# Will this change to a Trainium2 kernel pass its check?

The kernel runs 3 model parts in a row (fnetb, mingru, cerebras) on the 8 cores of one Trainium2 chip. It is written with Tile and Bass and kept as a source tree under src/, which a build step joins into one file. The check builds it, runs it in the instruction-level simulator with the race detector on, and compares the outputs with a reference. The source before the change passes.

## The change

~~~diff
--- a/src/cerebras/intake.py
+++ b/src/cerebras/intake.py
@@ -1,12 +1,12 @@
 from concourse import mybir
 from src.common.flip import gained
-from src.common.tick import wait
+from src.common.tick import wait, waits
 from src.cerebras.config import BIAS, GAIN
 A, IDENTITY = mybir.AluOpType, mybir.ActivationFunctionType.Identity
-def normalize(core, arrived):
+def normalize(core):
     c, (x, rows, st) = core, core.names("row_in", "rows_in", "stat_in")
     for eng in (c.DVE, c.ACT):
-        wait(eng, c.pool, arrived)
+        waits(eng, [c.links.rows.now, c.links.stats.now])
     a = c.act.by(c.ACT.activation(rows[:, 512:768], x[:, 512:768], IDENTITY, bias=st[:, 3:4], scale=st[:, 2:3]))
     d = c.dve.by(c.DVE.tensor_scalar(rows[:, 0:512], x[:, 0:512], st[:, 0:1], st[:, 2:3], op0=A.subtract, op1=A.mult))
     for tick in (c.dve, c.act):
--- a/src/cerebras/weights.py
+++ b/src/cerebras/weights.py
@@ -35,6 +35,7 @@
     c, mem, counts = core, core.mem, []
     wait(c.PE, c.dve, d)
     wait(c.PE, c.act, a)
+    wait(c.DVE, *c.links.cast.now)
     mask = mem["quarter"][:].unsqueeze(1).broadcast_to([128, 2, 192])
     for half, bank in enumerate((c.bank[0], c.bank[3])):
         for s in (0, 1):
--- a/src/common/exchange.py
+++ b/src/common/exchange.py
@@ -71,15 +71,10 @@
         self.arms(lambda arm, rank: 0, lambda rank: self.core.POOL.nop().then_inc(tick.sem, 1) if rank < 2 else None, settle=False)
         tick.arrives(1)
         return tick.now
-    def fan_out(self, arrived, theirs, mine, await_=()):
-        G, transfer = self.core.POOL, self.transfer
-        def send(arm, rank):
-            to = range(rank, 8, 2) if rank < 2 else ()
-            return sum(transfer(arm, r, arrived, theirs, mine(rank), share_out) for r in to)
-        def landed(rank):
-            for tick in await_:
-                G.wait_ge(tick.sem, 8)
-        return self.arms(send, landed if await_ else None, settle=False)
+    def fan_out(self, arrived, theirs, mine):
+        to = lambda rank: range(rank, 8, 2) if rank < 2 else ()
+        self.arms(lambda arm, rank: sum(self.transfer(arm, r, arrived, theirs, mine(rank), share_out) for r in to(rank)))
+        arrived.arrives(8)
     def swap(self, arrived, theirs, mine):
         send = lambda arm, rank: sum(self.transfer(arm, r, arrived, theirs(rank % 2), mine(r)) for r in (rank, rank ^ 1))
         return self.arms(send, lambda rank: self.core.POOL.wait_ge(arrived.sem, 32))
--- a/src/common/norm.py
+++ b/src/common/norm.py
@@ -6,7 +6,7 @@
 IDENTITY, SQRT = mybir.ActivationFunctionType.Identity, mybir.ActivationFunctionType.Sqrt
 def halves(core):
     return [core.bank[h][:, 0:384] for h in (0, 1)]
-def stats(core, pieces, eps, centred, ready=(), keep=None, of="", quick=False):
+def stats(core, pieces, eps, centred, ready=(), keep=None, of="", quick=False, between=None):
     c, raw = core, core.mem["raw" + of]
     for i in (0, 1):
         if ready:
@@ -20,6 +20,8 @@
     if keep is not None:
         c.holds(c.act, keep)
         c.kept = a
+    if between:
+        between()
     wait(c.DVE, c.dve, v)
     c.holds(c.dve, raw)
     return aggregate(c, raw[:], eps, centred, of, quick)
--- a/src/plan.py
+++ b/src/plan.py
@@ -26,10 +26,11 @@
     first, y, o = [*up, *down, *keys(0, 2), *gates[:1]], sides[:3], sides[3:]
     rows = [lambda: wait(core.SP, *core.table[2].now), *tables, *early_rows, *(row for pair in zip(first, small) for row in pair), *first[len(small) :]]
     rows.insert(rows.index(down[3]), lambda: core.stream.keep(DEEP))
+    rows.insert(rows.index(up[2]), ("first sum sent",))
     deep, shallow = (lambda: core.stream.keep(DEEP)), (lambda: core.stream.keep(DEPTH))
     rows += [*gates[1:3], shallow, *gates[3:], *keys(2, 4), *y, *o, *keys(4, 7), deep, *early(0, 2), *keys(7, 10), *gated[:2], ("steps sent",)]
     rows += [*gated[2:], shallow, *keys(10, 12), ("third sum sent",), *keys(12, 14), *gated_down, deep, *early(2, 8), shallow, *keys(14, 16)]
     rows += [*heads[:3], *later(8, 9), ("block sent",), *heads[3:4], ("rows sent",), *heads[4:6], *later(9, 12), *heads[6:], *later(12, 16)]
-    rows += [*dense[:4], ("mix sent",), *dense[4:5], ("x sent",), *dense[5:]]
+    rows += [*dense[:4], ("mix sent",), *dense[4:7], ("x sent",), *dense[7:]]
     core.stream.list(rows)
 
--- a/src/schedule.py
+++ b/src/schedule.py
@@ -22,7 +22,8 @@
     with c.section("all layers"):
         fnet_layer(c)
         gates_part(c)
-        attention(c, hand_over(c, gated_part(c)))
+        hand_over(c, gated_part(c))
+        attention(c)
         dense_part(c)
     rows = lambda ap, h, g: ap.rearrange("(g h a b) d -> h a g (b d)", g=4, h=2, b=4)[h, :, g : g + 2]
     wide = lambda ap, g: ap.rearrange("g (a b) d -> a g (b d)", b=4)[:, g : g + 2]
@@ -58,6 +59,8 @@
         tokens.add(c, k)
     ready = tokens.evacuate(c)
     sums.send(c, 0, columns.product(c, 1, ready))
+    c.marks["first sum sent"] = c.sum_sent
+    c.stream.pump()
     columns.product(c, 0, ready)
     c.columns.build(0)
     preload(c, F.Sqrt)
@@ -72,9 +75,10 @@
     c.columns.build(1)
     gates.biases(c)
     down.product(c, 0, xt, hid[0])
-def turn_over(c, e, ready, eps, centred, xt, gain, bias=None, keep=None, idle=0, function=None):
+def turn_over(c, e, ready, eps, centred, xt, gain, bias=None, keep=None, idle=0, function=None, flips=""):
     pieces = norm.halves(c)
-    counted = norm.stats(c, pieces, eps, centred, ready, keep, quick=True)
+    counted = norm.stats(c, pieces, eps, centred, ready, keep, quick=True, between=lambda: c.keys.flip(flips[:1]))
+    c.keys.flip(flips[1:])
     warm(c, idle)
     if centred:
         d, a = norm.scale(c, pieces, centred, counted)
@@ -95,7 +99,6 @@
     c.keys.flip("a")
     warm(c, 26)
     flipped = flip(c, mem["xt1"], [(c.dve, norm.diagonal(c, counted))], mem["keep"], mem["diag"], mingru.GAIN)
-    c.keys.flip("dddd")
     ready = sums.share(c, 1, mem["xt1"], flipped)
     send_rows(c, 0, (0, 1), mem["keep"])
     c.holds(c.dve, mem["keep"])
@@ -110,9 +113,9 @@
     c.stream.pump()
     c.late = Late(c.ACT, c.rank_on_act)
     prepared = trail.prepare(c, sided)
-    c.keys.flip("aaaaaa")
+    c.keys.flip("aaaaaadd")
     received = carry.receive(c)
-    c.keys.flip("aaaaaaa")
+    c.keys.flip("aaaaaaaa")
     counts = trail.trail(c, carry.combine(c, received), prepared)
     c.stream.pump()
     product = lambda s: out.product(c, s, "go", 6, lambda f: (c.dve, counts[s, f]), "out_bias")
@@ -123,18 +126,18 @@
     product(0)
 def gated_part(c):
     mem = c.mem
-    c.keys.flip("adada")
+    c.keys.flip("ada")
     summed = sums.receive(c, 2)
     c.stream.pump()
     wait(c.ACT, *c.rows_sent)
-    ready = turn_over(c, 2, summed, mingru.EPS, False, mem["xt0"], mingru.MLP_GAIN, keep=mem["keep"], idle=16, function=F.Silu)
+    ready = turn_over(c, 2, summed, mingru.EPS, False, mem["xt0"], mingru.MLP_GAIN, keep=mem["keep"], idle=8, function=F.Silu, flips="aa")
     counts = gated.up(c, mem["xt0"], ready)
     preload(c, F.Sqrt)
     c.stream.pump()
     sums.send(c, 3, blocks.product(c, 0, counts), s=0)
     c.marks["block sent"] = c.links.pass_on(c.links.block_sent)
     c.stream.pump()
-    c.keys.flip("adadadadadadad")
+    c.keys.flip("adadadadadadada")
     return counts
 def hand_over(c, counts):
     summed = sums.receive(c, 3)
@@ -145,26 +148,26 @@
     wait(c.POOL, c.act, a)
     wait(c.POOL, c.dve, d)
     c.links.fan_out(c.links.rows, c.mem["row_in"][:], lambda h: rows[64 * h : 64 * h + 64])
-    c.marks["rows sent"] = c.links.pass_on(c.links.rows_sent)
-    c.stream.pump()
     counted = norm.stats(c, [rows[:, 0:384], rows[:, 384:768]], cerebras.EPS, True, [(c.act, a), (c.dve, d)], quick=True)
     wait(c.POOL, *counted[1])
-    stat, both = c.mem["stat"][:, 0:4], (c.links.rows, c.links.stats)
-    v = c.links.fan_out(c.links.stats, c.mem["stat_in"][:, 0:4], lambda h: stat[64 * h : 64 * h + 64], both)
+    stat = c.mem["stat"][:, 0:4]
+    c.links.fan_out(c.links.stats, c.mem["stat_in"][:, 0:4], lambda h: stat[64 * h : 64 * h + 64])
+    c.marks["rows sent"] = c.links.pass_on(c.links.rows_sent)
+    c.stream.pump()
     c.holds(c.pool, *c.names("rows", "row_in", "stat", "stat_in"))
     c.holds(c.dve, rows)
-    return v
 def residual(c):
     x_slice, row_in = c.mem["x_slice"], c.mem["row_in"]
+    wait(c.POOL, *c.links.rows.now)
     c.sliced = c.links.swap(c.links.slices, lambda h: x_slice[64 * h : 64 * h + 64, :], lambda r: row_in[:, 192 * (r % 4) : 192 * (r % 4) + 192])
     c.holds(c.pool, row_in, x_slice)
-def attention(c, arrived):
+def attention(c):
     mem = c.mem
     c.stream.pump()
     c.keys.flip("adad")
     assert c.keys.n == BANKS
     c.stream.pump()
-    normalized = intake.normalize(c, arrived)
+    normalized = intake.normalize(c)
     warm(c, 8)
     ready = intake.flip(c, normalized)
     warm(c, 6)
~~~

## Review

The diff drops the await_ argument of fan_out, the returned tick of hand_over and the old place of the rows_sent mark. Starting from those names in the diff: where in src/ are links.rows, links.stats, links.cast, fan_out, pass_on and rows_sent set and read, and who else waits on them?

~~~text
$ grep -rnE 'fan_out|pass_on|rows_sent|links\.|\bcast\b|block_sent|sum_sent' src
src/schedule.py:38:    v = c.links.to_root(c.links.root[i][parities[0]], lambda r: c.parts[i][r % 2][r // 2], t[:], [r for r in range(8) if r % 2 in parities])
src/schedule.py:39:    c.rows_sent = (c.pool, v)
src/schedule.py:51:    c.links.greet(c.table[5].now)
src/schedule.py:120:    c.marks["third sum sent"] = c.sum_sent
src/schedule.py:129:    wait(c.ACT, *c.rows_sent)
src/schedule.py:135:    c.marks["block sent"] = c.links.pass_on(c.links.block_sent)
src/schedule.py:144:    wait(c.POOL, *c.links.cast.now)
src/schedule.py:147:    c.links.fan_out(c.links.rows, c.mem["row_in"][:], lambda h: rows[64 * h : 64 * h + 64])
src/schedule.py:148:    c.marks["rows sent"] = c.links.pass_on(c.links.rows_sent)
src/schedule.py:152:    stat, both = c.mem["stat"][:, 0:4], (c.links.rows, c.links.stats)
src/schedule.py:153:    v = c.links.fan_out(c.links.stats, c.mem["stat_in"][:, 0:4], lambda h: stat[64 * h : 64 * h + 64], both)
src/schedule.py:159:    c.sliced = c.links.swap(c.links.slices, lambda h: x_slice[64 * h : 64 * h + 64, :], lambda r: row_in[:, 192 * (r % 4) : 192 * (r % 4) + 192])
src/common/sums.py:24:        wait(eng, *c.links.sent.now)
src/common/sums.py:28:    c.sum_sent = c.pool, c.links.to_pair(c.links.pair[e], c.links.sent, into[:], out[:])
src/common/sums.py:33:    wait(c.PE, *c.links.pair[e].now)
src/common/sums.py:43:    c.links.to_pair(c.links.shared[e], c.links.lent, xt[:, 1], xt[:, 0])
src/common/sums.py:45:    return [ready, [c.links.shared[e].now]]
src/common/flip.py:21:        wait(eng, *c.links.lent.now)
src/common/exchange.py:20:        self.sent, self.lent, self.cast, self.read = (tick(n) for n in ("sent", "lent", "cast", "read"))
src/common/exchange.py:26:        self.block_sent, self.rows_sent = tick("block_sent"), tick("rows_sent")
src/common/exchange.py:39:        c, G, read = self.core, self.core.POOL, read or self.cast
src/common/exchange.py:48:        G.remote_dma_broadcast_einops(theirs, mine, arrived.sem, self.cast.sem, rearrange="R p (S f) -> S p R f")
src/common/exchange.py:49:        self.cast.arrives(G.remote_dma_broadcast_local_sem_inc)
src/common/exchange.py:51:        wait(G, *self.cast.now)
src/common/exchange.py:70:    def pass_on(self, tick):
src/common/exchange.py:74:    def fan_out(self, arrived, theirs, mine, await_=()):
src/common/exchange.py:99:                c.POOL.nop().then_inc(self.block_sent.sem, 1)
src/common/exchange.py:100:                c.POOL.nop().then_inc(self.rows_sent.sem, 1)
src/mingru/blocks.py:25:    wait(c.DVE, *c.links.pair[4].now)
src/mingru/carry.py:26:    c.links.gather(c.links.ends, mem["steps_t"][:, 1, :], mem["step_t"][:], False, "R p f -> S (R p) f")
src/mingru/carry.py:34:    c.ACT.wait_ge(c.links.ends.sem, c.late.count)
src/cerebras/mix.py:28:    waits(c.POOL, [c.links.sent.now, c.links.lent.now])
src/cerebras/mix.py:29:    wait(c.POOL, *c.links.ends.now)
src/cerebras/mix.py:31:    c.links.gather(c.links.mix, mem["all_mix"][:], mem["mix_t"][:], settle=False, read=c.links.mix_sent)
src/cerebras/mix.py:32:    c.marks["mix sent"] = c.links.mix_sent.now
src/cerebras/widen.py:9:        wait(eng, *c.links.x.now)
src/cerebras/dense.py:48:    wait(c.POOL, *c.links.sent.now)
src/cerebras/dense.py:51:    c.links.deal(c.links.shares, c.mem["came"][:], out[:])
src/cerebras/dense.py:58:    wait(c.PE, *c.links.shares.now)
src/cerebras/finish.py:9:    c.links.to_root(c.links.root[2][0], lambda r: gather[:, 192 * r : 192 * r + 192], mem["y_own"][:])
(43 lines in all)
~~~

The grep answered: links.cast is waited at schedule.py:144 and exchange.py:51, it is raised by deal at exchange.py:48-49 and is the default read tick at exchange.py:39, and block_sent and rows_sent are raised at exchange.py:99-100. Following fan_out there: how do arms, transfer, gather and settle order the Pool queue?

~~~text
$ cat -n src/common/exchange.py | sed -n '1,80p'
1	from concourse.libnrt import PhysicalAddress
2	from concourse.replica_groups import get_dma_mask_from_physical, logical_to_physical_core_id
3	from src.common.tick import Tick, wait
4	ARMS = 128
5	def route(arm, rank):
6	    there = PhysicalAddress.from_phys(logical_to_physical_core_id(arm.logical - arm.logical % 8 + rank))
7	    return dict(pid=there.pnc, routing_id=there.rid, dma_engine_mask=get_dma_mask_from_physical(arm.pa.phys, there.phys))
8	def engines(to):
9	    return bin(to["dma_engine_mask"]).count("1")
10	def share_out(arm, rank):
11	    to, narrow = route(arm, rank), min(route(arm, r)["dma_engine_mask"] for r in range(8))
12	    if to["dma_engine_mask"] != narrow:
13	        to["dma_engine_mask"] &= ~narrow
14	    assert engines(to) == 8, to
15	    return to
16	class Links:
17	    def __init__(self, core):
18	        tick = lambda name: Tick(core.tc, name, fresh=True)
19	        self.core = core
20	        self.sent, self.lent, self.cast, self.read = (tick(n) for n in ("sent", "lent", "cast", "read"))
21	        self.pair, self.shared = ([tick(f"{n}{e}") for e in range(k)] for n, k in (("pair", 5), ("shared", 3)))
22	        self.ends, self.mix, self.x = (tick(n) for n in ("ends_in", "mix_in", "x_in"))
23	        self.mix_sent, self.x_sent = tick("mix_sent"), tick("x_sent")
24	        self.shares = tick("shares_in")
25	        self.rows, self.stats, self.slices = (tick(n) for n in ("rows_in", "stats_in", "slices_in"))
26	        self.block_sent, self.rows_sent = tick("block_sent"), tick("rows_sent")
27	        self.hello = tick("hello")
28	        self.root = [[tick(f"root{i}{h}") for h in range(2 if i == 1 else 1)] for i in range(3)]
29	        self.reads = dict.fromkeys(range(8), 0)
30	        self.waited = dict.fromkeys(range(8), 0)
31	    def to_pair(self, arrived, read, theirs, mine):
32	        c = self.core
33	        for arm in c.POOL.switch_core_id(n=ARMS):
34	            c.POOL.remote_dma(theirs, mine, arrived.sem, read.sem, **route(arm, arm.logical % 8 ^ 1))
35	        arrived.arrives(16)
36	        read.arrives(16)
37	        return c.pool.by(c.POOL.nop())
38	    def gather(self, arrived, theirs, mine, settle=True, pattern="R p f -> S p R f", read=None):
39	        c, G, read = self.core, self.core.POOL, read or self.cast
40	        G.remote_dma_broadcast_einops(theirs, mine, arrived.sem, read.sem, repeat=pattern)
41	        read.arrives(G.remote_dma_broadcast_local_sem_inc)
42	        arrived.arrives(16)
43	        if settle:
44	            wait(G, *read.now)
45	        c.pool.by(G.nop())
46	    def deal(self, arrived, theirs, mine):
47	        c, G = self.core, self.core.POOL
48	        G.remote_dma_broadcast_einops(theirs, mine, arrived.sem, self.cast.sem, rearrange="R p (S f) -> S p R f")
49	        self.cast.arrives(G.remote_dma_broadcast_local_sem_inc)
50	        arrived.arrives(16)
51	        wait(G, *self.cast.now)
52	        c.pool.by(G.nop())
53	    def arms(self, send, landed=None, settle=True):
54	        c, after = self.core, dict(self.reads)
55	        for arm in c.POOL.switch_core_id(n=ARMS):
56	            rank = arm.logical % 8
57	            after[rank] = self.reads[rank] + send(arm, rank)
58	            if landed:
59	                if settle and after[rank] > self.waited[rank]:
60	                    c.POOL.wait_ge(self.read.sem, after[rank])
61	                landed(rank)
62	        self.reads = after
63	        if landed and settle:
64	            self.waited = dict(after)
65	        return c.pool.by(c.POOL.nop())
66	    def transfer(self, arm, rank, arrived, theirs, mine, by=route):
67	        to = by(arm, rank)
68	        self.core.POOL.remote_dma(theirs, mine, arrived.sem, self.read.sem, **to)
69	        return engines(to)
70	    def pass_on(self, tick):
71	        self.arms(lambda arm, rank: 0, lambda rank: self.core.POOL.nop().then_inc(tick.sem, 1) if rank < 2 else None, settle=False)
72	        tick.arrives(1)
73	        return tick.now
74	    def fan_out(self, arrived, theirs, mine, await_=()):
75	        G, transfer = self.core.POOL, self.transfer
76	        def send(arm, rank):
77	            to = range(rank, 8, 2) if rank < 2 else ()
78	            return sum(transfer(arm, r, arrived, theirs, mine(rank), share_out) for r in to)
79	        def landed(rank):
80	            for tick in await_:
~~~

The lines showed that transfer increments the destination tick through remote_dma and read locally, and the removed lines of the diff that the old fan_out, where await_ is given, waited on Pool for its ticks at 8; the order in gather only settles on cast when settle is true. From exchange.py:80 on: what do swap, to_root, and the block_sent and rows_sent increments at lines 99-100 do?

~~~text
$ cat -n src/common/exchange.py | sed -n '79,125p'
79	        def landed(rank):
80	            for tick in await_:
81	                G.wait_ge(tick.sem, 8)
82	        return self.arms(send, landed if await_ else None, settle=False)
83	    def swap(self, arrived, theirs, mine):
84	        send = lambda arm, rank: sum(self.transfer(arm, r, arrived, theirs(rank % 2), mine(r)) for r in (rank, rank ^ 1))
85	        return self.arms(send, lambda rank: self.core.POOL.wait_ge(arrived.sem, 32))
86	    def to_root(self, arrived, theirs, mine, ranks=range(8)):
87	        G, count = self.core.POOL, 12 * len(ranks)
88	        send = lambda arm, rank: self.transfer(arm, 0, arrived, theirs(rank), mine) if rank in ranks else 0
89	        return self.arms(send, lambda rank: G.wait_ge(arrived.sem, count) if rank == 0 else None)
90	    def greet(self, after):
91	        c, t = self.core, self.core.mem["hello"]
92	        v = c.dve.by(c.DVE.memset(t[:, 0:8], 0.0))
93	        wait(c.POOL, c.dve, v)
94	        wait(c.POOL, *after)
95	        send = lambda arm, rank: self.transfer(arm, rank ^ 1, self.hello, t[:, 8:16], t[:, 0:8])
96	        def landed(rank):
97	            c.POOL.wait_ge(self.hello.sem, 16)
98	            if rank >= 2:
99	                c.POOL.nop().then_inc(self.block_sent.sem, 1)
100	                c.POOL.nop().then_inc(self.rows_sent.sem, 1)
101	        self.arms(send, landed)
102	        c.holds(c.dve, t)
103	        c.holds(c.pool, t)
~~~

The lines showed that swap settles the read count and waits arrived at 32, and that greet raises block_sent and rows_sent on ranks 2 to 7 early. From the diff hunks of src/schedule.py: what order do the flips hold?

~~~text
$ cat -n src/schedule.py | sed -n '44,123p'
44	    c.stream.pump()
45	    consts.build(c)
46	    c.slots = [slots(c.DVE, c.rank_on_dve), slots(c.ACT, c.rank_on_act)]
47	    c.places = Places(c.DVE, c.rank_on_dve)
48	    blocks.mark_own(c)
49	    c.owned = c.dve.now
50	    warm(c, 36)
51	    c.links.greet(c.table[5].now)
52	    spare(c)
53	    angles.turn(c, 0)
54	    angles.turn(c, 1)
55	    for k in range(8):
56	        if k + 2 < 8:
57	            angles.turn(c, k + 2)
58	        tokens.add(c, k)
59	    ready = tokens.evacuate(c)
60	    sums.send(c, 0, columns.product(c, 1, ready))
61	    columns.product(c, 0, ready)
62	    c.columns.build(0)
63	    preload(c, F.Sqrt)
64	    summed = sums.receive(c, 0)
65	    c.stream.pump()
66	    xt = c.mem["xt0"]
67	    ready = turn_over(c, 0, summed, fnetb.EPS, True, xt, fnetb.GAIN, fnetb.BIAS, idle=12, function=F.Gelu_apprx_tanh)
68	    hid = up.up(c, xt, ready, lambda: (tables.spread_rows(c), prepare.build(c)))
69	    c.stream.pump()
70	    sums.send(c, 1, down.product(c, 1, xt, hid[1]))
71	    preload(c, F.Sqrt)
72	    c.columns.build(1)
73	    gates.biases(c)
74	    down.product(c, 0, xt, hid[0])
75	def turn_over(c, e, ready, eps, centred, xt, gain, bias=None, keep=None, idle=0, function=None):
76	    pieces = norm.halves(c)
77	    counted = norm.stats(c, pieces, eps, centred, ready, keep, quick=True)
78	    warm(c, idle)
79	    if centred:
80	        d, a = norm.scale(c, pieces, centred, counted)
81	        flipped = flip(c, xt, [(c.dve, d), (c.act, a)], c.mem["rows"], c.mem["ident"], gain, bias)
82	    else:
83	        flipped = flip(c, xt, [(c.dve, norm.diagonal(c, counted)), (c.act, c.kept)], keep, c.mem["diag"], gain)
84	    preload(c, function)
85	    warm(c, 12)
86	    return sums.share(c, e, xt, flipped)
87	def gates_part(c):
88	    mem = c.mem
89	    summed = sums.receive(c, 1)
90	    c.stream.pump()
91	    c.keys.flip("a")
92	    kept = finish.rows(c, norm.stats(c, norm.halves(c), fnetb.EPS, True, summed, quick=True))
93	    c.keys.flip("aaaaaa")
94	    counted = finish.mean_square(c, kept, mingru.EPS)
95	    c.keys.flip("a")
96	    warm(c, 26)
97	    flipped = flip(c, mem["xt1"], [(c.dve, norm.diagonal(c, counted))], mem["keep"], mem["diag"], mingru.GAIN)
98	    c.keys.flip("dddd")
99	    ready = sums.share(c, 1, mem["xt1"], flipped)
100	    send_rows(c, 0, (0, 1), mem["keep"])
101	    c.holds(c.dve, mem["keep"])
102	    c.holds(c.act, mem["keep"])
103	    preload(c, F.Sigmoid)
104	    gates.forget_and_feed(c, mem["xt1"], 0, ready[0])
105	    begun = sides.begin(c, mem["xt1"])
106	    gates.forget_and_feed(c, mem["xt1"], 1, ready[1])
107	    joined = carry.join(c, scan.ends(c))
108	    sided = sides.end(c, mem["xt1"], begun)
109	    carry.exchange(c, joined)
110	    c.stream.pump()
111	    c.late = Late(c.ACT, c.rank_on_act)
112	    prepared = trail.prepare(c, sided)
113	    c.keys.flip("aaaaaa")
114	    received = carry.receive(c)
115	    c.keys.flip("aaaaaaa")
116	    counts = trail.trail(c, carry.combine(c, received), prepared)
117	    c.stream.pump()
118	    product = lambda s: out.product(c, s, "go", 6, lambda f: (c.dve, counts[s, f]), "out_bias")
119	    sums.send(c, 2, product(1))
120	    c.marks["third sum sent"] = c.sum_sent
121	    c.stream.pump()
122	    preload(c, F.Sqrt)
123	    product(0)
~~~

From the diff hunks beyond schedule.py:123: what order do the hand_over, residual and attention calls hold, where is residual called, and what follows on Pool, DVE and ACT after the stats fan_out?

~~~text
$ cat -n src/schedule.py | sed -n '124,203p'
124	def gated_part(c):
125	    mem = c.mem
126	    c.keys.flip("adada")
127	    summed = sums.receive(c, 2)
128	    c.stream.pump()
129	    wait(c.ACT, *c.rows_sent)
130	    ready = turn_over(c, 2, summed, mingru.EPS, False, mem["xt0"], mingru.MLP_GAIN, keep=mem["keep"], idle=16, function=F.Silu)
131	    counts = gated.up(c, mem["xt0"], ready)
132	    preload(c, F.Sqrt)
133	    c.stream.pump()
134	    sums.send(c, 3, blocks.product(c, 0, counts), s=0)
135	    c.marks["block sent"] = c.links.pass_on(c.links.block_sent)
136	    c.stream.pump()
137	    c.keys.flip("adadadadadadad")
138	    return counts
139	def hand_over(c, counts):
140	    summed = sums.receive(c, 3)
141	    rows = c.mem["rows"]
142	    a, d = sums.copy(c, 0, rows, [n for _, n in summed])
143	    c.gated = counts
144	    wait(c.POOL, *c.links.cast.now)
145	    wait(c.POOL, c.act, a)
146	    wait(c.POOL, c.dve, d)
147	    c.links.fan_out(c.links.rows, c.mem["row_in"][:], lambda h: rows[64 * h : 64 * h + 64])
148	    c.marks["rows sent"] = c.links.pass_on(c.links.rows_sent)
149	    c.stream.pump()
150	    counted = norm.stats(c, [rows[:, 0:384], rows[:, 384:768]], cerebras.EPS, True, [(c.act, a), (c.dve, d)], quick=True)
151	    wait(c.POOL, *counted[1])
152	    stat, both = c.mem["stat"][:, 0:4], (c.links.rows, c.links.stats)
153	    v = c.links.fan_out(c.links.stats, c.mem["stat_in"][:, 0:4], lambda h: stat[64 * h : 64 * h + 64], both)
154	    c.holds(c.pool, *c.names("rows", "row_in", "stat", "stat_in"))
155	    c.holds(c.dve, rows)
156	    return v
157	def residual(c):
158	    x_slice, row_in = c.mem["x_slice"], c.mem["row_in"]
159	    c.sliced = c.links.swap(c.links.slices, lambda h: x_slice[64 * h : 64 * h + 64, :], lambda r: row_in[:, 192 * (r % 4) : 192 * (r % 4) + 192])
160	    c.holds(c.pool, row_in, x_slice)
161	def attention(c, arrived):
162	    mem = c.mem
163	    c.stream.pump()
164	    c.keys.flip("adad")
165	    assert c.keys.n == BANKS
166	    c.stream.pump()
167	    normalized = intake.normalize(c, arrived)
168	    warm(c, 8)
169	    ready = intake.flip(c, normalized)
170	    warm(c, 6)
171	    q = heads.query(c, ready)
172	    preload(c, F.Exp)
173	    multiplied = scores.multiply(c, q, heads.key(c, ready))
174	    residual(c)
175	    send_rows(c, 1, (0,), mem["rows"])
176	    scored = scores.cached(c, c.keys, q)
177	    new = scores.new(c, multiplied)
178	    c.stream.pump()
179	    d, a, spread = weights.rows(c, scored, new)
180	    v = heads.value(c)
181	    ready = weights.columns(c, d, a)
182	    mixed = mix.whole(c, ready, spread, v)
183	    preload(c, F.Sqrt)
184	    mix.exchange(c, mixed)
185	    c.stream.pump()
186	def dense_part(c):
187	    output.exchange(c, output.project(c))
188	    c.stream.pump()
189	    c.holds(c.pool, *c.parts[0], c.parts[1][0])
190	    a, d = sums.send(c, 4, blocks.product(c, 1, c.gated))
191	    c.second_read = [(c.act, a), (c.dve, d)]
192	    c.stream.pump()
193	    warm(c, 40)
194	    ready = widen.flip(c, widen.normalize(c))
195	    preload(c, F.Gelu_apprx_tanh)
196	    blocks.second(c)
197	    wait(c.POOL, *c.dve.now)
198	    send_rows(c, 1, (1,), c.mem["keep"])
199	    warm(c, 12)
200	    dense.exchange(c, dense.shares(c, ready))
201	    c.holds(c.pool, c.parts[1][1])
202	    warm(c, 30)
203	    last.finish(c, dense.total(c), c.third)
~~~

The lines showed that swap is reached through residual behind scores.multiply, and that before the change the rows_sent mark stands ahead of the stats send; the diff moves it behind. Starting from the tiles row_in, stat_in, rows_in, stat and the cast senders: which tiles of src/ are placed or named where, and which plan lines hold step_t, steps_t, quarter, row_in and stat_in?

~~~text
$ grep -rnE 'row_in|stat_in|"stat"|rows_in|step_t|quarter|"weights?"|in_turn|"rows"|"spread|wcols|weight_cols' src
src/schedule.py:81:        flipped = flip(c, xt, [(c.dve, d), (c.act, a)], c.mem["rows"], c.mem["ident"], gain, bias)
src/schedule.py:141:    rows = c.mem["rows"]
src/schedule.py:147:    c.links.fan_out(c.links.rows, c.mem["row_in"][:], lambda h: rows[64 * h : 64 * h + 64])
src/schedule.py:152:    stat, both = c.mem["stat"][:, 0:4], (c.links.rows, c.links.stats)
src/schedule.py:153:    v = c.links.fan_out(c.links.stats, c.mem["stat_in"][:, 0:4], lambda h: stat[64 * h : 64 * h + 64], both)
src/schedule.py:154:    c.holds(c.pool, *c.names("rows", "row_in", "stat", "stat_in"))
src/schedule.py:158:    x_slice, row_in = c.mem["x_slice"], c.mem["row_in"]
src/schedule.py:159:    c.sliced = c.links.swap(c.links.slices, lambda h: x_slice[64 * h : 64 * h + 64, :], lambda r: row_in[:, 192 * (r % 4) : 192 * (r % 4) + 192])
src/schedule.py:160:    c.holds(c.pool, row_in, x_slice)
src/schedule.py:175:    send_rows(c, 1, (0,), mem["rows"])
src/common/norm.py:27:    c, st = core, core.mem["stat" + of]
src/common/norm.py:42:    c, st, i = core, core.mem["stat" + of], EPS.index(eps)
src/common/norm.py:54:    c, st = core, core.mem["stat" + of]
src/common/norm.py:59:    c, st = core, core.mem["stat" + of]
src/common/norm.py:62:    c, st, diag = core, core.mem["stat"], core.mem["diag"]
src/common/norm.py:68:    c, st, rows, n = core, core.mem["stat" + of], core.mem["rows" + of], pieces[0].shape[1]
src/common/shared.py:4:    "send": ("act", 12288, (128, 768), BF), "rows": ("act", 13824, (128, 768), BF), "keep": ("act", 15360, (128, 768), BF),
src/common/shared.py:6:    "stat": ("act", 39424, (128, 8), F32), "raw": ("act", 39456, (128, 12), F32), "spare": ("act", 39520, (128, 8), F32),
src/common/exchange.py:25:        self.rows, self.stats, self.slices = (tick(n) for n in ("rows_in", "stats_in", "slices_in"))
src/fnetb/finish.py:7:    c, st, V, counts = core, core.mem["stat"], core.DVE, []
src/fnetb/finish.py:20:    c, mem, st = core, core.mem, core.mem["stat"]
src/fnetb/finish.py:25:        ins = c.ACT.activation(mem["rows"][:, at], mem["keep"][:, at], SQUARE, scale=768**-0.5, accum_out=total[:, h : h + 1])
src/fnetb/finish.py:29:    c.holds(c.act, *c.names("rows", "square_sums", "keep"))
src/mingru/plan.py:10:    "step_t": ("act", 35680, (12, 128), F32), "steps_t": ("act", 31584, (96, 2, 128), F32), "picked": ("act", 32608, (96, 128), F32), "opened": ("act", 3072, (128, 2, 256), BF),
src/mingru/carry.py:22:    v = c.dve.by(c.DVE.tensor_copy(mem["step_t"][:], bank[0:12, 0:128]))
src/mingru/carry.py:26:    c.links.gather(c.links.ends, mem["steps_t"][:, 1, :], mem["step_t"][:], False, "R p f -> S (R p) f")
src/mingru/carry.py:29:    c.holds(c.dve, mem["step_t"])
src/mingru/carry.py:30:    c.holds(c.pool, mem["step_t"])
src/cerebras/mix.py:8:        ins = c.PE.matmul(to, lhsT=mem["new_v"][:, 128 * i : 128 * i + 128], rhs=mem["spread"][:, i, :], start=False, stop=i == 2, skip_group_check=True)
src/cerebras/mix.py:23:    c.holds(c.pe, *c.names("new_v", "spread", "values", "weights_t"), out)
src/cerebras/intake.py:7:    c, (x, rows, st) = core, core.names("row_in", "rows_in", "stat_in")
src/cerebras/intake.py:13:        c.holds(tick, *c.names("row_in", "rows_in", "stat_in"))
src/cerebras/intake.py:23:            ins = c.PE.matmul(c.bank[h][:, 64 * i : 64 * i + 64], lhsT=mem["rows_in"][:, at : at + 128], rhs=mem["ident"][0:64, 0:64], start=True, stop=True)
src/cerebras/intake.py:32:    c.holds(c.pe, *c.names("rows_in", "ident"), c.bank[0], c.bank[1])
src/cerebras/widen.py:18:        c.holds(tick, x, rows, mem["stat"])
src/cerebras/plan.py:4:    "quarter": ("const", 6624, (128, 192), BF),
src/cerebras/plan.py:6:    "row_in": ("act", 16896, (64, 768), BF), "rows_in": ("act", 23040, (64, 768), BF), "stat_in": ("act", 39584, (64, 8), F32),
src/cerebras/plan.py:10:    "spread": ("act", 37376, (64, 3, 64), BF), "scores": ("act", 0, (128, 192), F32), "weights": ("act", 768, (64, 384), BF),
src/cerebras/weights.py:15:    r = softmax.exponentials(c, c.bank[3][0:64, 0:384], c.bank[2][0:64, 0:3], mem["weights"], peak, ready, SCALE)
src/cerebras/weights.py:18:    out, source = mem["fourfold"], mem["weights"][:].rearrange("p (i s n) -> p i s n", i=3, s=4)
(48 lines in all)
~~~

That grep showed step_t at offset 35680 of the act region (src/mingru/plan.py:10), row_in at 16896, rows_in at 23040 and stat_in at 39584 (src/cerebras/plan.py:6). From those lines: which tiles share the act offsets of step_t, row_in, stat_in and rows_in, across every plan file?

~~~text
$ grep -rnE '\("act", [0-9]+' src
src/common/shared.py:3:    "xt0": ("act", 0, (128, 2, 6, 128), BF), "xt1": ("act", 3072, (128, 2, 6, 128), BF), "hidden": ("act", 6144, (128, 12, 256), BF),
src/common/shared.py:4:    "send": ("act", 12288, (128, 768), BF), "rows": ("act", 13824, (128, 768), BF), "keep": ("act", 15360, (128, 768), BF),
src/common/shared.py:5:    **{f"recv{e}": ("act", 16896 + 1536 * e, (128, 768), BF) for e in range(4)},
src/common/shared.py:6:    "stat": ("act", 39424, (128, 8), F32), "raw": ("act", 39456, (128, 12), F32), "spare": ("act", 39520, (128, 8), F32),
src/common/shared.py:7:    "recv4": ("act", 34656, (128, 768), BF), "own": ("act", 38528, (128, 2, 128), BF),
src/common/shared.py:8:    "square_sums": ("act", 39552, (128, 2), F32), "diag": ("act", 13824, (128, 128), BF),
src/fnetb/plan.py:7:    "wide": ("values", LATER + 9216, (128, 768), F32), "gain_row": ("act", 23040, (1, 768), BF), "bias_row": ("act", 24576, (1, 768), BF),
src/mingru/plan.py:10:    "step_t": ("act", 35680, (12, 128), F32), "steps_t": ("act", 31584, (96, 2, 128), F32), "picked": ("act", 32608, (96, 128), F32), "opened": ("act", 3072, (128, 2, 256), BF),
src/cerebras/plan.py:6:    "row_in": ("act", 16896, (64, 768), BF), "rows_in": ("act", 23040, (64, 768), BF), "stat_in": ("act", 39584, (64, 8), F32),
src/cerebras/plan.py:7:    "all_mix": ("act", 26112, (128, 8, 192), BF),
src/cerebras/plan.py:8:    "all_x": ("act", 18432, (128, 8, 102), F32), "x_sent": ("act", 29600, (128, 102), F32), "h_t": ("act", 3072, (128, 12, 64), BF), "q_t": ("act", 4608, (128, 192), BF),
src/cerebras/plan.py:9:    "k_t": ("act", 4992, (128, 192), BF), "qk": ("act", 5376, (128, 192), F32), "new_v": ("act", 36608, (64, 384), BF),
src/cerebras/plan.py:10:    "spread": ("act", 37376, (64, 3, 64), BF), "scores": ("act", 0, (128, 192), F32), "weights": ("act", 768, (64, 384), BF),
src/cerebras/plan.py:11:    "fourfold": ("act", 23040, (64, 3, 4, 128), BF), "weights_t": ("act", 34656, (128, 4, 192), BF), "mix_t": ("act", 36192, (128, 192), BF),
src/cerebras/plan.py:12:    "x_own": ("act", 37760, (128, 192), F32), "end_bias": ("act", 30368, (1, 192), BF),
src/cerebras/plan.py:13:    "x_slice": ("act", 30752, (128, 192), BF), "peak": ("act", 31136, (64, 16), F32), "y_own": ("act", 31200, (128, 192), BF),
src/cerebras/plan.py:14:    "wide_rows": ("act", 31584, (128, 1536), BF), "h2_t": ("act", 0, (128, 12, 128), BF), "hidden3": ("act", 3072, (128, 6, 128), BF),
src/cerebras/plan.py:15:    "shares": ("act", 6144, (128, 1536), BF), "came": ("act", 26112, (128, 8, 192), BF),
~~~

The plans show weights_t from 34656 with 4 times 192 times 2 bytes, which ends at 36192, so it covers step_t at 35680 (12 rows, 128 times 4 bytes). Following weights_t and the new wait of the diff: which engines write weights_t in columns, and does the cast wait precede each of them?

~~~text
$ cat -n src/cerebras/weights.py | sed -n '1,60p'
1	from concourse import mybir
2	from src.common import softmax
3	from src.common.tick import wait
4	from src.cerebras.config import SCALE
5	A = mybir.AluOpType
6	COPY = mybir.ActivationFunctionType.Copy
7	def rows(core, scored, new):
8	    c, mem, peak = core, core.mem, core.mem["peak"]
9	    wait(c.PE, c.dve, scored)
10	    for i in range(3):
11	        lhsT = mem["scores"][:].rearrange("p (b h) -> p h b", h=3)[:, i]
12	        ins = c.PE.transpose(c.bank[3][0:64, 128 * i : 128 * i + 128], lhsT, mem["ident32"][:])
13	    v = c.pe.by(ins)
14	    ready = [(c.pe, v), (c.pe, new)]
15	    r = softmax.exponentials(c, c.bank[3][0:64, 0:384], c.bank[2][0:64, 0:3], mem["weights"], peak, ready, SCALE)
16	    wait(c.DVE, c.dve, r)
17	    wait(c.ACT, c.dve, r)
18	    out, source = mem["fourfold"], mem["weights"][:].rearrange("p (i s n) -> p i s n", i=3, s=4)
19	    for i in range(3):
20	        to = out[:, i].rearrange("p s (f n) -> p s f n", f=4)
21	        inp = source[:, i].unsqueeze(2).broadcast_to([64, 4, 4, 32])
22	        if i == 2:
23	            a = c.act.by(c.ACT.activation(to, inp, COPY, scale=peak[:, 6 + i : 7 + i]))
24	        else:
25	            d = c.dve.by(c.DVE.tensor_scalar(to, inp, peak[:, 6 + i : 7 + i], None, op0=A.mult))
26	    w = c.dve.by(c.DVE.tensor_tensor(peak[:, 12:15], peak[:, 9:12], peak[:, 6:9], op=A.mult))
27	    wait(c.DVE, c.dve, w)
28	    for i in range(3):
29	        s = c.dve.by(c.DVE.tensor_scalar(mem["spread"][:, i, :], mem["ident"][0:64, 0:64], peak[:, 12 + i : 13 + i], None, op0=A.mult))
30	    c.holds(c.pe, *c.names("scores", "ident32"), c.bank[3])
31	    c.holds(c.act, mem["weights"], peak, out, c.bank[3])
32	    c.holds(c.dve, mem["weights"], peak, out, *c.names("spread", "ident"), c.bank[2], c.bank[3])
33	    return d, a, s
34	def columns(core, d, a):
35	    c, mem, counts = core, core.mem, []
36	    wait(c.PE, c.dve, d)
37	    wait(c.PE, c.act, a)
38	    mask = mem["quarter"][:].unsqueeze(1).broadcast_to([128, 2, 192])
39	    for half, bank in enumerate((c.bank[0], c.bank[3])):
40	        for s in (0, 1):
41	            for i in range(3):
42	                to = bank[:, 192 * s : 192 * s + 192].rearrange("p (b h) -> p h b", h=3)[:, i]
43	                ins = c.PE.matmul(to, lhsT=mem["fourfold"][:, i, 2 * half + s, :], rhs=mem["ident"][0:64, 0:64], start=True, stop=True)
44	        wait(c.DVE, c.pe, c.pe.by(ins))
45	        out = mem["weights_t"][:, 2 * half : 2 * half + 2, :]
46	        counts.append(c.dve.by(c.DVE.tensor_tensor(out, bank[:, 0:384].rearrange("p (s f) -> p s f", s=2), mask, op=A.mult)))
47	    c.holds(c.pe, *c.names("fourfold", "ident"), c.bank[0], c.bank[3])
48	    c.holds(c.dve, *c.names("weights_t", "quarter"), c.bank[0], c.bank[3])
49	    return counts
~~~

DVE is the writer of weights_t at weights.py:46, behind the new cast wait. The diff also moves key flips and stream marks. From the names flip, pump, keep and marks in the diff: in which files and lines are the key flipper, the stream, DEEP and DEPTH, holds and waits defined?

~~~text
$ grep -rnE 'def (flip|pump|holds|keep|list|names|waits|wait|keys|early|by|now|arrives)\b|DEEP|DEPTH|BANKS|class |\.marks|keys\.(n|flip)' src
src/schedule.py:4:from src.cerebras.keys import BANKS, Keys
src/schedule.py:91:    c.keys.flip("a")
src/schedule.py:93:    c.keys.flip("aaaaaa")
src/schedule.py:95:    c.keys.flip("a")
src/schedule.py:98:    c.keys.flip("dddd")
src/schedule.py:113:    c.keys.flip("aaaaaa")
src/schedule.py:115:    c.keys.flip("aaaaaaa")
src/schedule.py:120:    c.marks["third sum sent"] = c.sum_sent
src/schedule.py:126:    c.keys.flip("adada")
src/schedule.py:135:    c.marks["block sent"] = c.links.pass_on(c.links.block_sent)
src/schedule.py:137:    c.keys.flip("adadadadadadad")
src/schedule.py:148:    c.marks["rows sent"] = c.links.pass_on(c.links.rows_sent)
src/schedule.py:164:    c.keys.flip("adad")
src/schedule.py:165:    assert c.keys.n == BANKS
src/common/flip.py:11:def flip(core, xt, ready, rows, by, gain, bias=None):
src/common/arena.py:5:class Arena:
src/common/core.py:6:class Core:
src/common/core.py:23:        self.marks = {}
src/common/core.py:29:    def holds(self, tick, *tensors):
src/common/core.py:32:    def names(self, *names):
src/common/core.py:34:class Section:
src/common/stream.py:3:UNIT, UNITS, DEPTH, DEEP = 1536, REGION["ring"][1] // 1536, 6, 9
src/common/stream.py:17:class Load:
src/common/stream.py:21:class Stream:
src/common/stream.py:23:        self.core, self.ticks = core, [Tick(core.tc, f"load{i}") for i in range(DEEP)]
src/common/stream.py:25:        self.flown, self.depth = [], DEPTH
src/common/stream.py:27:    def list(self, rows):
src/common/stream.py:40:    def keep(self, depth):
src/common/stream.py:42:    def pump(self):
src/common/stream.py:53:            if row[0] in c.marks:
src/common/stream.py:54:                wait(c.SP, *c.marks[row[0]])
src/common/stream.py:55:            return row[0] in c.marks
src/common/stream.py:63:            tick = self.ticks[len(self.flown) % DEEP]
src/common/tick.py:1:class Tick:
src/common/tick.py:5:    def by(self, ins, k=1):
src/common/tick.py:9:    def arrives(self, k):
src/common/tick.py:13:    def now(self):
src/common/tick.py:15:def wait(eng, tick, value):
src/common/tick.py:19:def waits(eng, pairs):
src/common/columns.py:7:class Columns:
(61 lines in all)
~~~

The grep pointed to src/common/stream.py for keep, pump and the marks, with DEPTH 6 and DEEP 9 at line 3, and to src/cerebras/keys.py for Keys. Following the moved marks and pumps: when does pump stop, and what does a load wait for when its ring slot is not yet released by a flip?

~~~text
$ cat -n src/common/stream.py | sed -n '1,80p'
1	from src.common.arena import REGION
2	from src.common.tick import Tick, wait, waits
3	UNIT, UNITS, DEPTH, DEEP = 1536, REGION["ring"][1] // 1536, 6, 9
4	RUN = 1536
5	PART = 2048
6	def cut(out, source):
7	    shape = out.shape
8	    n, d = (1, shape[1]) if len(shape) == 2 else shape[1:]
9	    run = RUN if 2 * d > RUN else None
10	    if len(shape) == 2:
11	        k = -(-2 * d // PART)
12	        return [(out[:, i * d // k : (i + 1) * d // k], source[:, i * d // k : (i + 1) * d // k], run) for i in range(k)]
13	    if run:
14	        return [(out[:, i, :], source[:, i, :], run) for i in range(n)]
15	    step = -(-n // -(-2 * n * d // PART))
16	    return [(out[:, i : min(i + step, n), :], source[:, i : min(i + step, n), :], None) for i in range(0, n, step)]
17	class Load:
18	    def __init__(self, name, source, shape, units, at):
19	        self.name, self.source, self.shape, self.units, self.at = name, source, shape, units, at
20	        self.tensor, self.landed, self.freed = None, [], None
21	class Stream:
22	    def __init__(self, core):
23	        self.core, self.ticks = core, [Tick(core.tc, f"load{i}") for i in range(DEEP)]
24	        self.rows, self.loads, self.by_name, self.next, self.head, self.issued = [], [], {}, 0, 0, 0
25	        self.flown, self.depth = [], DEPTH
26	        self.placed = {}
27	    def list(self, rows):
28	        for row in rows:
29	            if callable(row) or len(row) != 4:
30	                self.rows.append(row)
31	                continue
32	            name, source, shape, units = row
33	            if self.head % UNITS + units > UNITS:
34	                self.head += UNITS - self.head % UNITS
35	            load = Load(name, source, shape, units, self.head)
36	            self.head += units
37	            self.rows.append(load)
38	            self.loads.append(load)
39	            self.by_name[name] = load
40	    def keep(self, depth):
41	        self.depth = depth
42	    def pump(self):
43	        while self.next < len(self.rows) and self.write(self.rows[self.next]):
44	            self.next += 1
45	    def write(self, row):
46	        c = self.core
47	        if isinstance(row, Load):
48	            return self.ring_load(row)
49	        if callable(row):
50	            row()
51	            return True
52	        if len(row) == 1:
53	            if row[0] in c.marks:
54	                wait(c.SP, *c.marks[row[0]])
55	            return row[0] in c.marks
56	        if row[4] not in c.free:
57	            return False
58	        self.placed[row[0]] = self.fly(row[3], row[1], row[2], c.free[row[4]])
59	        return True
60	    def fly(self, out, source, tensor, free):
61	        c, raised = self.core, []
62	        for to, piece, run in cut(out, source):
63	            tick = self.ticks[len(self.flown) % DEEP]
64	            if len(self.flown) >= self.depth:
65	                wait(c.SP, *self.flown[-self.depth])
66	            waits(c.SP, free)
67	            self.flown.append((tick, tick.by(c.SP.dma_start(out=to, in_=piece, max_dma_last_dim=run), 16)))
68	            raised.append(self.flown[-1])
69	            c.holds(tick, tensor)
70	        return raised
71	    def ring_load(self, load):
72	        c, i = self.core, self.issued
73	        over = [x for x in self.loads[:i] if x.at < load.at + load.units - UNITS and x.at + x.units > load.at - UNITS]
74	        if any(x.freed is None for x in over):
75	            return False
76	        load.tensor = c.mem.place(load.name, "ring", load.at % UNITS * UNIT, load.shape)
77	        load.landed = self.fly(load.tensor[:], load.source, load.tensor, [(c.pe, max(x.freed for x in over))] if over else [])
78	        self.issued += 1
79	        return True
80	    def use(self, *names):
~~~

pump stops at a mark not yet set and at a ring load whose overlapped loads have freed equal to None; a set mark makes SP wait. From the src/plan.py hunk: which rows, in particular the small loads and keys, now stand behind the first sum mark?

~~~text
$ cat -n src/plan.py | sed -n '1,36p'
1	from src.cerebras import config as cerebras_config
2	from src.cerebras import plan as cerebras
3	from src.common import columns, consts, shared
4	from src.common.stream import DEEP, DEPTH
5	from src.common.tick import wait
6	from src.fnetb import config as fnetb_config
7	from src.fnetb import plan as fnetb
8	from src.mingru import config as mingru_config
9	from src.mingru import plan as mingru
10	def place(core):
11	    for table in (consts.PLAN, columns.PLAN, shared.PLAN, fnetb.TENSORS, mingru.TENSORS, cerebras.TENSORS):
12	        core.mem.plan(table)
13	    core.columns.list(core.early, fnetb_config.COLUMNS)
14	    core.columns.list(core.small, mingru_config.COLUMNS + cerebras_config.COLUMNS)
15	def stream(core):
16	    ins, values = core.ins, core.mem["values"]
17	    keys = lambda first, last: cerebras.keys(ins, first, last)
18	    early = lambda a, b: cerebras.values(ins, values, a, b, "values, first half")
19	    later = lambda a, b: cerebras.values(ins, values, a, b, "values, second half")
20	    first = (("gain_row", "fnetb_g_b0"), ("bias_row", "fnetb_b_b0"), ("down_bias", "fnetb_b_m0down"))
21	    last = (("out_bias", "mingru_b_o"), ("v_bias", "cerebras_b_v"), ("o_bias", "cerebras_b_o"), ("end_bias", "cerebras_b_down"))
22	    early_rows = core.columns.loads(0) + [lambda v=v: consts.put(core, core.early, *v) for v in first]
23	    small = core.columns.loads(1) + [lambda v=v: consts.put(core, core.last, *v) for v in last]
24	    tables, up, down, gates, sides = fnetb.tables(ins), fnetb.up(ins), fnetb.down(ins), mingru.gates(ins), mingru.sides(ins)
25	    gated, gated_down, heads, dense = mingru.up(ins), mingru.down(ins), cerebras.heads(ins), cerebras.dense(ins)
26	    first, y, o = [*up, *down, *keys(0, 2), *gates[:1]], sides[:3], sides[3:]
27	    rows = [lambda: wait(core.SP, *core.table[2].now), *tables, *early_rows, *(row for pair in zip(first, small) for row in pair), *first[len(small) :]]
28	    rows.insert(rows.index(down[3]), lambda: core.stream.keep(DEEP))
29	    deep, shallow = (lambda: core.stream.keep(DEEP)), (lambda: core.stream.keep(DEPTH))
30	    rows += [*gates[1:3], shallow, *gates[3:], *keys(2, 4), *y, *o, *keys(4, 7), deep, *early(0, 2), *keys(7, 10), *gated[:2], ("steps sent",)]
31	    rows += [*gated[2:], shallow, *keys(10, 12), ("third sum sent",), *keys(12, 14), *gated_down, deep, *early(2, 8), shallow, *keys(14, 16)]
32	    rows += [*heads[:3], *later(8, 9), ("block sent",), *heads[3:4], ("rows sent",), *heads[4:6], *later(9, 12), *heads[6:], *later(12, 16)]
33	    rows += [*dense[:4], ("mix sent",), *dense[4:5], ("x sent",), *dense[5:]]
34	    core.stream.list(rows)
~~~

With the mark that the diff inserts before up[2], the rows from up[2] on, interleaved with the small rows from the third on, stand behind the first sum mark, down among them; keys(4,7) and keys(7,10) stand ahead of the steps mark. Following the flips that now come later than the pump at schedule.py:110: how large is the ring, how many units does a side load take, and where is freed set?

~~~text
$ grep -rnE '"ring"|REGION =|freed|Keys\(|BANKS|PER\b|self\.n\b|c\.free\[|"steps sent"|def (keys|sides|gates|up|down)\(ins|return \[\(f?"|return \[\(' src
src/schedule.py:4:from src.cerebras.keys import BANKS, Keys
src/schedule.py:19:    c.turned, c.keys, c.pairs, c.scanned = [], Keys(c), 0, [0, 0]
src/schedule.py:165:    assert c.keys.n == BANKS
src/common/arena.py:3:REGION = {"const": (0, 7168), "keys": (7168, 49152), "values": (56320, 49152), "ring": (105472, 67584), "act": (173056, 39744)}
src/common/stream.py:3:UNIT, UNITS, DEPTH, DEEP = 1536, REGION["ring"][1] // 1536, 6, 9
src/common/stream.py:12:        return [(out[:, i * d // k : (i + 1) * d // k], source[:, i * d // k : (i + 1) * d // k], run) for i in range(k)]
src/common/stream.py:14:        return [(out[:, i, :], source[:, i, :], run) for i in range(n)]
src/common/stream.py:16:    return [(out[:, i : min(i + step, n), :], source[:, i : min(i + step, n), :], None) for i in range(0, n, step)]
src/common/stream.py:20:        self.tensor, self.landed, self.freed = None, [], None
src/common/stream.py:58:        self.placed[row[0]] = self.fly(row[3], row[1], row[2], c.free[row[4]])
src/common/stream.py:74:        if any(x.freed is None for x in over):
src/common/stream.py:76:        load.tensor = c.mem.place(load.name, "ring", load.at % UNITS * UNIT, load.shape)
src/common/stream.py:77:        load.landed = self.fly(load.tensor[:], load.source, load.tensor, [(c.pe, max(x.freed for x in over))] if over else [])
src/common/stream.py:91:            load.freed = self.core.pe.n
src/common/tick.py:4:        self.name, self.n, self.base, self.seen = name, 0, 0, {}
src/common/tick.py:7:        self.n += k
src/common/tick.py:8:        return self.n
src/common/tick.py:10:        self.n += k
src/common/tick.py:11:        return self.n
src/common/tick.py:14:        return self, self.n
src/common/columns.py:9:        self.core, self.first, self.n = core, {}, 0
src/common/columns.py:12:        rows, start = [], self.n
src/common/columns.py:15:            self.first[name] = self.n
src/common/columns.py:16:            rows.append((self.n - start, source))
src/common/columns.py:17:            self.n += source.shape[0] // 128
src/fnetb/tokens.py:30:    c.free["values, first half"] = [c.pe.now]
src/fnetb/plan.py:12:    return [(f"{t}_d{j}", w[t][128 * j : 128 * j + 128, :], (128, 768), 1) for j in range(3) for t in w]
src/fnetb/plan.py:13:def up(ins):
src/fnetb/plan.py:15:    return [(f"fup{k}", w[128 * k : 128 * k + 128, :], (128, 1536), 2) for k in range(6)]
src/fnetb/plan.py:16:def down(ins):
src/fnetb/plan.py:18:    return [(f"fdown{k}", w[k], (128, 2, 768), 2) for k in range(6)]
src/plan.py:30:    rows += [*gates[1:3], shallow, *gates[3:], *keys(2, 4), *y, *o, *keys(4, 7), deep, *early(0, 2), *keys(7, 10), *gated[:2], ("steps sent",)]
src/mingru/trail.py:21:    c.free["values, second half"] = [c.dve.now]
src/mingru/plan.py:15:def gates(ins):
src/mingru/plan.py:17:    return [(f"g{n}{k}", w[n][k], (128, 2, 768), 2) for k in range(3) for n in "fu"]
src/mingru/plan.py:18:def sides(ins):
src/mingru/plan.py:19:    return [(f"g{n}{k}", pairs(ins, f"mingru_w_{n}")[k], (128, 2, 768), 2) for n in "yo" for k in range(3)]
src/mingru/plan.py:20:def up(ins):
src/mingru/plan.py:22:    return [(f"{n}{k}", w[n][k], (128, 3, 1024), 4) for k in range(2) for n in ("mg", "mu")]
src/mingru/plan.py:23:def down(ins):
(54 lines in all)
~~~

The grep gave a 67584-byte ring in units of 1536, so 44 units, 2 per side load, and Keys built at schedule.py:19; key sizes were not printed; freed starts as None at stream.py:20, is read at stream.py:74 and 77 and is set to the PE count at stream.py:91. Flip totals are 48 before and after. Left open: key load size, Keys' PSUM bank, mingru tiles at computed offsets. Does the check on the changed kernel pass?

## Verdict

1. The change drops Pool's wait for rows and stats (exchange.py:79-82). DVE and ACT now wait on those ticks directly, flips move later, and stream marks move.
2. Heaviest risk: weights_t (34656 to 36192) covers step_t (35680), which the unsettled gather reads (carry.py:26); holds at carry.py:30 records only a Pool tick. Before, DVE waited for the Pool tick behind the cast wait at schedule.py:144. Now DVE waits on cast at the head of weights.columns, before its write at weights.py:46. The grep shows no cast increment between gather and there; deal comes later in dense. Closed.
3. row_in: Pool reads it in swap. The old guard was the wait at 8; the new guard is wait(POOL, rows.now) in residual. Each rank gets one 8-engine transfer (share_out), so 8 is met by that transfer. stat_in is read behind stats at 8. Closed.
4. The reads of rows and stat by remote DMA stay unsettled until swap waits for the read count (exchange.py:58-60), as arms keeps summing them. Closed.
5. Marks: at a set mark SP waits for its tick, a Pool tick for the first sum and links.rows_sent for rows sent; small loads behind the first sum mark feed columns.build(1) or later biases, likely. For the rows sent mark after stats, no need of a later load is seen.
6. Flips: 8 instead of 12 stand before the pump at schedule.py:110. Ring has 44 units; key size unseen, so whether a load at that pump lies over keys not yet freed stays open. Open: key banks and computed mingru offsets, weighed low.

Forecast: passes.

## The check

~~~text
tile_stack_fnetb_mingru_cerebras.py: 52 modules, 1819 lines
Relative error of output 0 in the simulator: 3.646e-03
Relative error of output 1 in the simulator: 6.632e-03
Relative error of output 2 in the simulator: 7.648e-03
1 passed
~~~

## What the pass rests on

The kernel passed, with relative errors up to 7.648e-03. The trace rested on the gather of step_t at src/mingru/carry.py:26, of which single lines were printed by grep. From that line: is there any wait on cast in carry besides schedule.py:144, and what orders the receive on ACT with the end of the read of step_t?

~~~text
$ cat -n src/mingru/carry.py | sed -n '1,60p'
1	from concourse import bass, mybir
2	from src.common.tick import wait
3	A = mybir.AluOpType
4	def in_order(core, tile, width):
5	    flat, places = tile[:].rearrange("p s c -> p (s c)"), core.places
6	    return flat[:, bass.ds(places.first[width], width)], flat[:, bass.ds(places.second[width], width)]
7	def join(core, v):
8	    c, V, step = core, core.DVE, core.mem["step"]
9	    first, second = in_order(c, c.mem["last"], 12)
10	    two = lambda ap: ap.rearrange("p (k f) -> p k f", k=2)
11	    wait(V, c.dve, v)
12	    v = c.dve.by(V.tensor_tensor(two(step[:]), two(first), second[:, 6:12].unsqueeze(1).broadcast_to([128, 2, 6]), op=A.mult))
13	    wait(V, c.dve, v)
14	    v = c.dve.by(V.tensor_tensor(step[:, 0:6], step[:, 0:6], second[:, 0:6], op=A.add))
15	    c.holds(c.dve, step, c.mem["last"])
16	    return v
17	def exchange(core, v):
18	    c, mem, bank = core, core.mem, core.bank[0]
19	    wait(c.PE, c.dve, v)
20	    w = c.pe.by(c.PE.transpose(bank[0:12, 0:128], mem["step"][:], mem["ident32"][:]))
21	    wait(c.DVE, c.pe, w)
22	    v = c.dve.by(c.DVE.tensor_copy(mem["step_t"][:], bank[0:12, 0:128]))
23	    c.DVE.memset(mem["joined"][:], 0.0)
24	    c.cleared = c.dve.by(c.DVE.memset(mem["steps_t"][:, 0, :], 0.0))
25	    wait(c.POOL, c.dve, v)
26	    c.links.gather(c.links.ends, mem["steps_t"][:, 1, :], mem["step_t"][:], False, "R p f -> S (R p) f")
27	    c.marks["steps sent"] = c.pool.now
28	    c.holds(c.pe, *c.names("step", "ident32"), bank)
29	    c.holds(c.dve, mem["step_t"])
30	    c.holds(c.pool, mem["step_t"])
31	def receive(core):
32	    c, mem, bank = core, core.mem, core.bank[0]
33	    wait(c.ACT, c.dve, c.cleared)
34	    c.ACT.wait_ge(c.links.ends.sem, c.late.count)
35	    steps = mem["steps_t"][:].rearrange("p s f -> p (s f)")[:, bass.ds(c.late.column, 128)]
36	    wait(c.PE, c.act, c.act.by(c.ACT.copy(mem["picked"][:], steps)))
37	    v = c.pe.by(c.PE.transpose(bank[:, 0:96], mem["picked"][:], mem["ident32"][0:96, 0:96]))
38	    c.holds(c.pe, mem["picked"], mem["ident32"], bank)
39	    c.holds(c.act, mem["steps_t"], mem["picked"])
40	    c.holds(c.dve, mem["steps_t"])
41	    return v
42	def combine(core, received):
43	    c, V, out, joined = core, core.DVE, core.mem["carries"], core.mem["joined"]
44	    steps = c.bank[0][:, 0:72].rearrange("p (g h k) -> p h k g", g=3, h=2)
45	    wait(V, c.pe, received)
46	    for k in (0, 1):
47	        to = joined[:, k, :].rearrange("p (h f g) -> p h f g", h=2, g=4)[:, :, :, 1:4]
48	        v = c.dve.by(V.tensor_copy(to, steps[:, :, 6 * k : 6 * k + 6]))
49	    wait(V, c.dve, v)
50	    v = c.dve.by(V.tensor_tensor_scan(out[:], joined[:, 1, :], joined[:, 0, :], 0.0, op0=A.mult, op1=A.add))
51	    wait(V, c.dve, v)
52	    entering = out[:, bass.ds(c.places.entering, 6, step=4)]
53	    first, second = in_order(c, c.mem["carry"], 6)
54	    ends, _ = in_order(c, c.mem["last"], 12)
55	    V.tensor_copy(first, entering)
56	    v = c.dve.by(V.tensor_tensor(second, entering, ends[:, 6:12], op=A.mult))
57	    wait(V, c.dve, v)
58	    v = c.dve.by(V.tensor_tensor(second, second, ends[:, 0:6], op=A.add))
59	    c.holds(c.dve, out, joined, *c.names("carry", "last"), c.bank[0])
60	    return v
~~~

The lines show no cast wait in carry.py; ACT waits for ends at late.count (line 34), which counts arrivals and not the end of this core's own read of step_t. What does the check report when the cast wait of DVE in weights.columns is taken away and all else is kept?

The wait on links.cast in weights.columns guards the bytes 35680 to 36192 of the act region: the unsettled gather reads step_t there (carry.py:26), and DVE writes weights_t there (weights.py:46). The Pool tick in holds at carry.py:30 marks only the nop after the gather's issue. With the old wait of DVE on Pool gone, nothing seen orders the end of that read before the DVE write on a rank of 2 or more, which sends no rows in fan_out, so the race detector should name DVE's tensor_tensor and the broadcast.

~~~diff
--- a/src/cerebras/weights.py
+++ b/src/cerebras/weights.py
@@ -35,7 +35,6 @@
     c, mem, counts = core, core.mem, []
     wait(c.PE, c.dve, d)
     wait(c.PE, c.act, a)
-    wait(c.DVE, *c.links.cast.now)
     mask = mem["quarter"][:].unsqueeze(1).broadcast_to([128, 2, 192])
     for half, bank in enumerate((c.bank[0], c.bank[3])):
         for s in (0, 1):
~~~

A data race is likely: the race detector should stop the run with a RaceCondition between the DVE write of weights_t at src/cerebras/weights.py:45 or 46 and the remote broadcast's read of step_t from src/mingru/carry.py:26.

~~~text
tile_stack_fnetb_mingru_cerebras.py: 52 modules, 1818 lines
E   concourse.bass_interp.WorkerRaceCondition: Worker process crashed during simulation: 3 (exit code 1), 4 (exit code 1), 5 (exit code 1), 6 (exit code 1), 7 (exit code 1), 8 (exit code 1)
E   Worker 3 raised bass_rust.RaceCondition: Single-core race (core 2)
E   WRITE(timed_kernel/weights_t_169) without proper synchronization with prior op READ(timed_kernel/step_t_142) that updates cast to 16, but this WRITE only waited on cast >= 0. The prior op reads the source of core 2's remote-DMA group 6: 8 of 8 directions arrived; core 2 semaphore 137: arrival value 2, this WRITE is ordered after 16; core 3 semaphore 137: arrival value 4, this WRITE is ordered after 16; core 4 semaphore 137: arrival value 4, this WRITE is ordered after 0; core 6 semaphore 137: arrival value 4, this WRITE is ordered after 0; core 7 semaphore 137: arrival value 4, this WRITE is ordered after 0; core 5 semaphore 137: arrival value 4, this WRITE is ordered after 0; core 1 semaphore 137: arrival value 4, this WRITE is ordered after 0; core 0 semaphore 137: arrival value 4, this WRITE is ordered after 0 (semaphore values counted in increments since the start of the program).
E   Prior Instruction I-3586 :  PL RemoteDMABroadcastHostgenTriggerAnt wait:S[dve]>=69 out=[dt.float32@timed_kernel/steps_t_143_set+128:[[256, 96], [1, 128]]] in=[dt.float32@timed_kernel/step_t_142_set:[[128, 12], [1, 128]]] contiguous_bytes=512 remote_sem=137 remote_sem_name=ends_in local_sem_update=SyncUpdate(sync_type='semaphore', id=127, ant_name='cast', update_mode='sem-add-imm', update_value=16, update_reg=None) src_stride_d=0 src_stride_i=262144 src_stride_j=0 dst_stride_s=3145728 dst_stride_i=262144 dst_stride_j=0 dim_i=12 dim_j=1 dst_shared=False cce=0 cce_dtype=0 replica_group_size=8 port_peer_only=False  layer=timed_kernel
E   Current Instruction I-7505 : DVE TensorTensor wait:S[pe]>=128 out=[dt.bfloat16@timed_kernel/weights_t_169_set+384:[[768, 128], [1, 384]]] in=[dt.float32@bank3_set:[[512, 128], [1, 384]], dt.bfloat16@timed_kernel/quarter_151_set:[[192, 128], [0, 2], [1, 192]]] op=AluOpType.mult  update:S[dve]++1 layer=timed_kernel
E   Prior READ AP: PhysicalAccessPattern(ap=[[128, 12], [1, 128]], offset=0, dtype=dt.float32, dynamic_ap_info=None, memref='timed_kernel/step_t_142', memsetref='timed_kernel/step_t_142_set', shape_register=None, bass_ap=None)
E   Current WRITE AP: PhysicalAccessPattern(ap=[[768, 128], [1, 384]], offset=384, dtype=dt.bfloat16, dynamic_ap_info=None, memref='timed_kernel/weights_t_169', memsetref='timed_kernel/weights_t_169_set', shape_register=None, bass_ap=None)
E   Shadow view of prior READ:723
E   Shadow view of current WRITE:1748
E   Prior Instruction Traceback:
E     File "test_sim_stack_fnetb_mingru_cerebras.py", line 1161, in test_tile_stack_fnetb_mingru_cerebras
E       _rtest()
E     File "test_sim_stack_fnetb_mingru_cerebras.py", line 867, in test_tile_stack_fnetb_mingru_cerebras
E       _ret = tile_stack_fnetb_mingru_cerebras_kernel(tc, ins, outs)
E     File "src/main.py:17, in tile_stack_fnetb_mingru_cerebras_kernel
E       schedule__run(tc, ins, outs)
E     File "src/schedule.py:24, in schedule__run
E       schedule__gates_part(c)
E     File "src/schedule.py:112, in schedule__gates_part
E       mingru_carry__exchange(c, joined)
E     File "src/mingru/carry.py:26, in mingru_carry__exchange
E       c.links.gather(c.links.ends, mem["steps_t"][:, 1, :], mem["step_t"][:], False, "R p f -> S (R p) f")
E     File "src/common/exchange.py:40, in gather
E       G.remote_dma_broadcast_einops(theirs, mine, arrived.sem, read.sem, repeat=pattern)
E     File "concourse/bass.py", line 830, in remote_dma_broadcast_einops
E   Current Instruction Traceback:
E     File "test_sim_stack_fnetb_mingru_cerebras.py", line 1161, in test_tile_stack_fnetb_mingru_cerebras
E       _rtest()
E     File "test_sim_stack_fnetb_mingru_cerebras.py", line 867, in test_tile_stack_fnetb_mingru_cerebras
E       _ret = tile_stack_fnetb_mingru_cerebras_kernel(tc, ins, outs)
E     File "src/main.py:17, in tile_stack_fnetb_mingru_cerebras_kernel
E       schedule__run(tc, ins, outs)
E     File "src/schedule.py:26, in schedule__run
E       schedule__attention(c)
E     File "src/schedule.py:184, in schedule__attention
E       ready = cerebras_weights__columns(c, d, a)
E     File "src/cerebras/weights.py:46, in cerebras_weights__columns
E       counts.append(c.dve.by(c.DVE.tensor_tensor(out, bank[:, 0:384].rearrange("p (s f) -> p s f", s=2), mask, op=cerebras_weights__A.mult)))
E   caused by RuntimeError: in instruction I-7505: OpDebugInfo(OpDebugInfoData { op_name: None, tensorizer_id: None, filename: Some("tile_stack_fnetb_mingru_cerebras.py"), lineno: Some(951), bass_funcname: Some("cerebras_weights__columns"), kernel_name: Some("test_tile_stack_fnetb_mingru_cerebras:timed_kernel"), 
E   (The other workers' errors are in this exception's `raised`, and on stderr.)
1 failed
~~~

## Why

In the changed kernel DVE no longer waits for the Pool tick that hand_over returned, which stood behind Pool's wait on cast in src/schedule.py. The wait on cast added in weights.columns (src/cerebras/weights.py) keeps DVE's write of weights_t, act bytes 34656 to 36192, behind the gather's read of step_t at 35680 (src/mingru/carry.py:26). With that line removed, the run stopped with a RaceCondition on core 2: the write had waited only on cast >= 0, while the read updates cast to 16. The runs do not isolate the new rows and stats waits, the moved flips or the stream marks. In these runs DVE's write of weights_t over step_t held where DVE waited on cast, directly or through a Pool tick behind Pool's cast wait, and raced on core 2 where DVE had neither.

Read before the verdict: src/common/exchange.py:1-80, src/common/exchange.py:79-125, src/schedule.py:44-123, src/schedule.py:124-203, src/cerebras/weights.py:1-60, src/common/stream.py:1-80, src/plan.py:1-36.
